# Will this change to a Trainium2 kernel pass its check?

The kernel runs 3 model parts in a row (pe, gru, lumina) on the 8 cores of one Trainium2 chip. It is written with Tile and Bass and kept as a source tree under src/, which a build step joins into one file. The check builds it, runs it in the instruction-level simulator with the race detector on, and compares the outputs with a reference. The source before the change passes.

## The change

~~~diff
--- a/src/common/norm.py
+++ b/src/common/norm.py
@@ -22,13 +22,15 @@
     mean = sb.bank(banks[0])[:, 0:n].unsqueeze(1).broadcast_to([P, chunks, n])
     k.dve.after(k.pe, total)
     k.dve.after(k.dve, x_mark)
-    centred = k.dve.mark(nc.vector.scalar_tensor_tensor(out=c, in0=mean, scalar=-1.0 / width, in1=x, op0=ALU.mult, op1=ALU.add))
+    half, squares, centred = chunks // 2, [], {}
+    for a, b in ((0, half), (half, chunks)):
+        centred[a] = k.dve.mark(
+            nc.vector.scalar_tensor_tensor(out=c[:, a:b], in0=mean[:, a:b], scalar=-1.0 / width, in1=x[:, a:b], op0=ALU.mult, op1=ALU.add)
+        )
     if idle:
         idle(0)
-    k.act.after(k.dve, centred)
-    half = chunks // 2
-    squares = []
     for a, b in ((0, half), (half, chunks)):
+        k.act.after(k.dve, centred[a])
         m = k.act.mark(nc.scalar.activation(out=sq[:, a:b], in_=c[:, a:b], func=ACT.Square))
         squares += [(sq[:, i], k.act, m) for i in range(a, b)]
     total = sums(k, squares, banks[1], n)
@@ -36,7 +38,7 @@
         idle(1)
     m = root(k, banks[1], n, total, width, eps, ln, rstd)
     k.dve.after(k.act, m)
-    k.dve.after(k.dve, centred)
+    k.dve.after(k.dve, centred[half])
     m = k.dve.chain(nc.vector.tensor_mul(c, c, rstd.unsqueeze(1).broadcast_to([P, chunks, n])))
     k.act.after(k.dve, m)
     marks = [(line, affine(k, line, out[:, i], c[:, i], gain(i), bias(i))) for i, line in ((i, (k.dve, k.act)[i % 2]) for i in range(chunks))]
--- a/src/common/softmax.py
+++ b/src/common/softmax.py
@@ -32,8 +32,10 @@
 def score_unit(k, ring, q, keys, n, scale, probs, probs_free):
     nc = k.nc
     u, bank = ring.take(k)
-    ps = k.sb.bank(bank)[:, 0:n]
-    ring.written[u] = k.pe.mark(nc.tensor.matmul(ps, lhsT=keys, rhs=q, start=True, stop=True))
+    ps = k.sb.bank(bank)[:, 0 : len(keys) * n].rearrange("p (t n) -> p t n", n=n)
+    for t, tile in enumerate(keys):
+        inst = nc.tensor.matmul(ps[:, t], lhsT=tile, rhs=q, start=True, stop=True)
+    ring.written[u] = k.pe.mark(inst)
     k.act.after(k.pe, ring.written[u])
     k.act.after(*probs_free)
     ring.read[u] = (k.act, k.act.mark(nc.scalar.activation(out=probs, in_=ps, func=ACT.Exp, scale=scale)))
--- a/src/pe/attention.py
+++ b/src/pe/attention.py
@@ -24,21 +24,26 @@
         mark = k.dve.mark(nc.vector.reduce_max(out=m, in_=sb.pe_m2[:, h, 0:tiles], axis=AXIS.X))
         s.rows[job] = softmax.max_rows(k, m, mark, tiles, s.max_ring, sb.pe_qa[64:65, h, t0 : t0 + n])
     return [lambda t=t, i=i: unit(t, i) for i in range(2) for t in range(tiles)] + [finish]
-def score(k, s, job, t):
+def units_of(job):
+    tiles = 512 // CHUNKS[job[0]][3]
+    return [(job, t, tiles) for t in range(0, TILES, tiles)]
+def score(k, s, job, t, tiles):
     sb, (j, h) = k.sb, job
     _, _, t0, n, _, _ = CHUNKS[j]
     probs = (sb.pe_PT0, sb.pe_PT1)[h]
     if t == 0:
         k.pe.after(k.dve, s.rows[job])
-    free = (k.pe, s.weighed.get((j - 1, h, t)))
-    s.scored[job, t] = softmax.score_unit(k, s.score_ring, sb.pe_qa[:, h, t0 : t0 + n], sb.pe_ka[:, h, t * P : (t + 1) * P], n, SCALE, probs[:, t, 0:n], free)
-def value(k, s, job, t):
+    free = (k.pe, s.weighed.get((j - 1, h, t + tiles - 1)))
+    keys = [sb.pe_ka[:, h, u * P : (u + 1) * P] for u in range(t, t + tiles)]
+    s.scored[job, t] = softmax.score_unit(k, s.score_ring, sb.pe_qa[:, h, t0 : t0 + n], keys, n, SCALE, probs[:, t : t + tiles, 0:n], free)
+def value(k, s, job, t, tiles):
     sb, (j, h) = k.sb, job
     n = CHUNKS[j][3]
     probs = (sb.pe_PT0, sb.pe_PT1)[h]
     if t == 0:
         k.pe.after(k.dve, s.divided.get((j - 1, h)))
-    s.weighed[j, h, t] = softmax.value_unit(k, sb.bank(BANKS_OUT[h])[:, 0:n], sb.pe_va[:, t, h * P : h * P + P], probs[:, t, 0:n], s.scored[job, t], t == 0, t == TILES - 1)
+    for u in range(t, t + tiles):
+        s.weighed[j, h, u] = softmax.value_unit(k, sb.bank(BANKS_OUT[h])[:, 0:n], sb.pe_va[:, u, h * P : h * P + P], probs[:, u, 0:n], s.scored[job, t], u == 0, u == TILES - 1)
 def invert(k, s, job):
     sb, (j, h) = k.sb, job
     n = CHUNKS[j][3]
@@ -72,7 +77,7 @@
     k.pe.after(k.dve, p.values[len(CHUNKS) - 1])
     tables.use(k, tables.ATTENTION)
     maxes = s.maxes
-    units = [(job, t) for job in JOBS for t in range(TILES)]
+    units = [unit for job in JOBS for unit in units_of(job)]
     later = {}
     for _ in range(9 - 4 + LEAD):
         maxes.pop(0)()
@@ -82,9 +87,9 @@
         if maxes:
             maxes.pop(0)()
         if 2 <= i < len(units) + 2:
-            job, t = units[i - 2]
-            value(k, s, job, t)
-            if t == TILES - 1:
+            job, t, tiles = units[i - 2]
+            value(k, s, job, t, tiles)
+            if t + tiles == TILES:
                 later[i + LATER[0]] = lambda job=job: invert(k, s, job)
                 later[i + LATER[1]] = lambda job=job: divide(k, s, job)
         if i in later:
~~~

## Review

The change batches score matmuls of several key tiles into one PSUM bank and one Exp, and splits centring into two halves. This look at src/pe/attention.py, the file with the largest hunks, asks how CHUNKS, the score ring, the waits and the unit loop are set before the change.

~~~text
$ cat -n src/pe/attention.py | sed -n '1,80p'
1	from src.common import banks, softmax, tables
2	from src.common.names import AXIS, P
3	from src.pe.config import CHUNKS, SCALE, TILES
4	PIECES = ((0, 640), (640, 640))
5	BANKS_MAX, BANKS_SCORE, BANKS_OUT = banks.of("max")[::2], banks.of("score"), banks.of("out")
6	JOBS = [(j, h) for j in range(len(CHUNKS)) for h in range(2)]
7	LEAD = 1
8	LATER = (1, 3)
9	class State:
10	    def __init__(self):
11	        self.max_ring, self.score_ring = softmax.Pass(BANKS_MAX), softmax.Pass(BANKS_SCORE)
12	        self.rows, self.scored, self.weighed, self.inverse, self.divided = {}, {}, {}, {}, {}
13	def max_units(k, s, job):
14	    sb, nc = k.sb, k.nc
15	    j, h = job
16	    _, _, t0, n, _, _ = CHUNKS[j]
17	    tiles = n // P
18	    def unit(t, i):
19	        k0, width = PIECES[i]
20	        softmax.max_unit(k, s.max_ring, sb.pe_qa[:, h, t0 + t * P : t0 + (t + 1) * P], sb.pe_ka[:, h], k0, width, sb.pe_m2[:, h, t, i : i + 1])
21	    def finish():
22	        m = sb.pe_m1[:, h, 0:tiles]
23	        k.dve.after(*s.max_ring.read[s.max_ring.count - 1])
24	        mark = k.dve.mark(nc.vector.reduce_max(out=m, in_=sb.pe_m2[:, h, 0:tiles], axis=AXIS.X))
25	        s.rows[job] = softmax.max_rows(k, m, mark, tiles, s.max_ring, sb.pe_qa[64:65, h, t0 : t0 + n])
26	    return [lambda t=t, i=i: unit(t, i) for i in range(2) for t in range(tiles)] + [finish]
27	def score(k, s, job, t):
28	    sb, (j, h) = k.sb, job
29	    _, _, t0, n, _, _ = CHUNKS[j]
30	    probs = (sb.pe_PT0, sb.pe_PT1)[h]
31	    if t == 0:
32	        k.pe.after(k.dve, s.rows[job])
33	    free = (k.pe, s.weighed.get((j - 1, h, t)))
34	    s.scored[job, t] = softmax.score_unit(k, s.score_ring, sb.pe_qa[:, h, t0 : t0 + n], sb.pe_ka[:, h, t * P : (t + 1) * P], n, SCALE, probs[:, t, 0:n], free)
35	def value(k, s, job, t):
36	    sb, (j, h) = k.sb, job
37	    n = CHUNKS[j][3]
38	    probs = (sb.pe_PT0, sb.pe_PT1)[h]
39	    if t == 0:
40	        k.pe.after(k.dve, s.divided.get((j - 1, h)))
41	    s.weighed[j, h, t] = softmax.value_unit(k, sb.bank(BANKS_OUT[h])[:, 0:n], sb.pe_va[:, t, h * P : h * P + P], probs[:, t, 0:n], s.scored[job, t], t == 0, t == TILES - 1)
42	def invert(k, s, job):
43	    sb, (j, h) = k.sb, job
44	    n = CHUNKS[j][3]
45	    mine, sums = softmax.halves(h == 1)
46	    k.act.after(k.pe, s.weighed[j, h, TILES - 1])
47	    k.act.after(k.dve, s.divided.get((j - 1, h)))
48	    k.act.chain(softmax.log(k, sb.pe_ln[mine, 0:n], sb.bank(BANKS_OUT[h])[sums, 0:n]))
49	    s.inverse[job] = k.act.mark(softmax.inverse(k, sb.pe_rl[mine, 0:n], sb.pe_ln[mine, 0:n]))
50	def divide(k, s, job):
51	    sb, (j, h) = k.sb, job
52	    _, _, _, n, each, own = CHUNKS[j]
53	    mine = softmax.halves(h == 1)[0]
54	    src = sb.bank(BANKS_OUT[h])[mine, 0:n].rearrange("p (c w) -> p c w", w=each)
55	    rec = sb.pe_rl[mine, 0:n].rearrange("p (c w) -> p c w", w=each)
56	    k.dve.after(k.act, s.inverse[job])
57	    s.divided[job] = k.dve.mark(k.nc.vector.tensor_mul(sb.pe_mix[mine, :, own : own + each], src, rec))
58	    if h == 1:
59	        k.pool.after(k.dve, s.divided[job])
60	        k.x.scatter(f"mix{j}", sb.pe_mixall[:, :, own : own + each], sb.pe_mix[:, :, own : own + each])
61	def begin(k, p):
62	    s = State()
63	    s.maxes = [call for job in JOBS for call in max_units(k, s, job)]
64	    k.pe.after(k.dve, p.turns[1, 1].done)
65	    k.pe.after(k.pool, p.blank)
66	    for which in range(2):
67	        k.pe.after(k.act, p.raw[2, which])
68	    for _ in range(4):
69	        s.maxes.pop(0)()
70	    return s
71	def run(k, p, s):
72	    k.pe.after(k.dve, p.values[len(CHUNKS) - 1])
73	    tables.use(k, tables.ATTENTION)
74	    maxes = s.maxes
75	    units = [(job, t) for job in JOBS for t in range(TILES)]
76	    later = {}
77	    for _ in range(9 - 4 + LEAD):
78	        maxes.pop(0)()
79	    for i in range(len(units) + 2 + LATER[-1]):
80	        if i < len(units):
~~~

The lines show that score looks up s.rows[job] at t == 0, and the context lines of the diff show that one max call is popped per turn of the unit loop while any is left, so fewer units per job could outrun maxes. The next question, from the CHUNKS and TILES names in units_of, is which chunk widths and tile counts exist and who else uses them, since 512 // n must divide TILES.

~~~text
$ grep -rnE 'CHUNKS|TILES\b|score_unit|value_unit|pe_PT0|pe_m2|pe_ka\b' src
src/pe/first.py:3:from src.pe.config import CHUNKS, TILES, by_block
src/pe/first.py:12:    return k.pool.chain(nc.gpsimd.memset(sb.pe_ka[64:128, :, :], 1.0))
src/pe/first.py:19:    for t in range(TILES + 4):
src/pe/first.py:20:        if t < TILES:
src/pe/first.py:23:        if 0 <= t - 1 < TILES:
src/pe/first.py:25:        if 0 <= t - 2 < TILES:
src/pe/first.py:33:            c = CHUNKS[i]
src/pe/first.py:37:            project.turn(k, p, i, CHUNKS[i], angles.copied)
src/pe/first.py:38:            project.values(k, p, i, CHUNKS[i], marks[i][2], bias)
src/pe/first.py:41:            marks[i] = project.products(k, p, i, CHUNKS[i], [(k.act, n.copied[t - 2]), (k.dve, scaled)])
src/pe/first.py:42:            project.raw(k, p, i, CHUNKS[i][3], marks[i])
src/pe/norm.py:4:from src.pe.config import CHUNKS, EPS, KC
src/pe/norm.py:39:    first, blocks, at, n, _, _ = CHUNKS[min(t // 4, 2)]
src/pe/config.py:5:TILES = TOKENS // P
src/pe/config.py:10:CHUNKS = ((0, 4, 0, 512, 64, 0), (4, 4, 512, 512, 64, 64), (8, 2, 1024, 256, 32, 128))
src/pe/layer.py:9:from src.pe.config import TILES
src/pe/layer.py:15:        self.x = [Batch(tc, f"x{t}") for t in range(TILES)]
src/pe/layer.py:28:    loads.x[TILES - 1].done(k.sp)
src/pe/layer.py:35:        k.stream.push(key, out, in_, [(k.dve, k.norms.rows[TILES - 1])])
src/pe/project.py:3:from src.pe.config import CHUNKS, KC
src/pe/project.py:65:    for which, dst in enumerate((sb.pe_qa, sb.pe_ka)):
src/pe/plan.py:3:X_TILES = W_DN + 45056
src/pe/plan.py:11:    ("pe_x", X_TILES, (P, 10, 1024), BF, "start", "qkv"),
src/pe/plan.py:19:    ("pe_ka", A0 + 34304, (P, 2, 1280), BF, "start", "att"),
src/pe/plan.py:27:    ("pe_PT0", A0, (P, 10, 512), BF, "att", "att"),
src/pe/plan.py:29:    ("pe_m2", A0 + 20480, (P, 2, 4, 2), F32, "att", "att"),
src/pe/attention.py:3:from src.pe.config import CHUNKS, SCALE, TILES
src/pe/attention.py:6:JOBS = [(j, h) for j in range(len(CHUNKS)) for h in range(2)]
src/pe/attention.py:16:    _, _, t0, n, _, _ = CHUNKS[j]
src/pe/attention.py:20:        softmax.max_unit(k, s.max_ring, sb.pe_qa[:, h, t0 + t * P : t0 + (t + 1) * P], sb.pe_ka[:, h], k0, width, sb.pe_m2[:, h, t, i : i + 1])
src/pe/attention.py:24:        mark = k.dve.mark(nc.vector.reduce_max(out=m, in_=sb.pe_m2[:, h, 0:tiles], axis=AXIS.X))
src/pe/attention.py:29:    _, _, t0, n, _, _ = CHUNKS[j]
src/pe/attention.py:30:    probs = (sb.pe_PT0, sb.pe_PT1)[h]
src/pe/attention.py:34:    s.scored[job, t] = softmax.score_unit(k, s.score_ring, sb.pe_qa[:, h, t0 : t0 + n], sb.pe_ka[:, h, t * P : (t + 1) * P], n, SCALE, probs[:, t, 0:n], free)
src/pe/attention.py:37:    n = CHUNKS[j][3]
src/pe/attention.py:38:    probs = (sb.pe_PT0, sb.pe_PT1)[h]
src/pe/attention.py:41:    s.weighed[j, h, t] = softmax.value_unit(k, sb.bank(BANKS_OUT[h])[:, 0:n], sb.pe_va[:, t, h * P : h * P + P], probs[:, t, 0:n], s.scored[job, t], t == 0, t == TILES - 1)
src/pe/attention.py:44:    n = CHUNKS[j][3]
src/pe/attention.py:46:    k.act.after(k.pe, s.weighed[j, h, TILES - 1])
src/pe/attention.py:52:    _, _, _, n, each, own = CHUNKS[j]
(56 lines in all)
~~~

CHUNKS at src/pe/config.py:10 has widths 512, 512 and 256, so units_of gives units of one tile for two chunks and of two tiles for the last, and pe_PT0 holds 10 tiles of 512. This read of the softmax.py hunk's file asks how Pass.take, score_unit, value_unit and their waits work.

~~~text
$ cat -n src/common/softmax.py | sed -n '1,70p'
1	from src.common.names import ACT, AXIS, P
2	class Pass:
3	    def __init__(self, banks):
4	        self.banks, self.count, self.written, self.read = banks, 0, {}, {}
5	    def take(self, k):
6	        u = self.count
7	        self.count += 1
8	        if u >= len(self.banks):
9	            k.pe.after(*self.read[u - len(self.banks)])
10	        return u, self.banks[u % len(self.banks)]
11	def max_unit(k, ring, q, keys, k0, n, out):
12	    nc = k.nc
13	    u, bank = ring.take(k)
14	    ps = k.sb.bank(bank, 2)
15	    for at in range(0, n, 512):
16	        m = min(512, n - at)
17	        inst = nc.tensor.matmul(ps[:, at : at + m], lhsT=q, rhs=keys[:, k0 + at : k0 + at + m], start=True, stop=True)
18	    ring.written[u] = k.pe.mark(inst)
19	    k.dve.after(k.pe, ring.written[u])
20	    ring.read[u] = (k.dve, k.dve.mark(nc.vector.reduce_max(out=out, in_=ps[:, 0:n], axis=AXIS.X)))
21	def max_rows(k, m, mark, count, ring, q_row):
22	    nc = k.nc
23	    u, bank = ring.take(k)
24	    ps = k.sb.bank(bank)[64:65, 0 : count * P]
25	    k.pe.after(k.dve, mark)
26	    for i in range(count):
27	        inst = nc.tensor.matmul(ps[:, i * P : (i + 1) * P], lhsT=m[:, i : i + 1], rhs=k.sb.k_minus[:, :], start=True, stop=True)
28	    ring.written[u] = k.pe.mark(inst)
29	    k.dve.after(k.pe, ring.written[u])
30	    ring.read[u] = (k.dve, k.dve.mark(nc.vector.tensor_copy(q_row, ps)))
31	    return ring.read[u][1]
32	def score_unit(k, ring, q, keys, n, scale, probs, probs_free):
33	    nc = k.nc
34	    u, bank = ring.take(k)
35	    ps = k.sb.bank(bank)[:, 0:n]
36	    ring.written[u] = k.pe.mark(nc.tensor.matmul(ps, lhsT=keys, rhs=q, start=True, stop=True))
37	    k.act.after(k.pe, ring.written[u])
38	    k.act.after(*probs_free)
39	    ring.read[u] = (k.act, k.act.mark(nc.scalar.activation(out=probs, in_=ps, func=ACT.Exp, scale=scale)))
40	    return ring.read[u][1]
41	def value_unit(k, out, values, probs, probs_mark, first, last):
42	    k.pe.after(k.act, probs_mark)
43	    return k.pe.mark(k.nc.tensor.matmul(out, lhsT=values, rhs=probs, start=first, stop=last))
44	def halves(odd):
45	    return (slice(64, 128), slice(0, 64)) if odd else (slice(0, 64), slice(64, 128))
46	def log(k, out, sums):
47	    return k.nc.scalar.activation(out=out, in_=sums, func=ACT.Ln)
48	def inverse(k, out, logs):
49	    return k.nc.scalar.activation(out=out, in_=logs, func=ACT.Exp, scale=-1.0)
~~~

The list cut at 40 lines shows a call of score_unit at src/pe/attention.py:34 and leaves open whether there are others; the change turns its keys argument from one tile into a list. This grep over the whole of src/ asks who calls score_unit and norm.py's root and affine, which the norm.py hunk's context lines use, and where the norm's callers lie.

~~~text
$ grep -rnE 'score_unit|score\(|value\(|\broot\(|norm\.[a-z_]+\(|affine\(|idle|import.*norm' src
src/pe/first.py:2:from src.pe import attention, norm, project
src/pe/first.py:21:            norm.stats(k, n, t, loads.x[t])
src/pe/first.py:22:            norm.rows(k, n, t)
src/pe/first.py:24:            norm.scale(k, n, t - 1)
src/pe/first.py:27:            norm.turn(k, n, t - 2, banks.of("tile"), project.BANK_SPARE, IDLE.get(t, 0))
src/pe/norm.py:30:def turn(k, s, t, banks, spare, idle):
src/pe/norm.py:33:    warm(k, spare, idle)
src/pe/output.py:1:from src.common import banks, norm, vectors
src/pe/output.py:18:def run(k, x_mark, attention, idle):
src/pe/output.py:45:    return norm.feature_norm(
src/pe/output.py:47:        sb.k_eps[:, 0:1], BANKS_NORM, sb.pe_h2[:, :, :], lambda i: vectors.col(k, "pe_g_m", i), lambda i: vectors.col(k, "pe_b_m", i), idle,
src/pe/layer.py:49:    def idle(i):
src/pe/layer.py:57:    h2 = output.run(k, x_mark, s, idle)
src/pe/attention.py:27:def score(k, s, job, t):
src/pe/attention.py:34:    s.scored[job, t] = softmax.score_unit(k, s.score_ring, sb.pe_qa[:, h, t0 : t0 + n], sb.pe_ka[:, h, t * P : (t + 1) * P], n, SCALE, probs[:, t, 0:n], free)
src/pe/attention.py:35:def value(k, s, job, t):
src/pe/attention.py:81:            score(k, s, *units[i])
src/pe/attention.py:86:            value(k, s, job, t)
src/common/norm.py:2:def affine(k, line, out, x, scale, shift):
src/common/norm.py:12:def root(k, bank, n, mark, width, eps, ln, rstd):
src/common/norm.py:19:def feature_norm(k, x, x_mark, parts, c, sq, ln, rstd, chunks, n, width, eps, banks, out, gain, bias, idle=None):
src/common/norm.py:26:    if idle:
src/common/norm.py:27:        idle(0)
src/common/norm.py:35:    if idle:
src/common/norm.py:36:        idle(1)
src/common/norm.py:37:    m = root(k, banks[1], n, total, width, eps, ln, rstd)
src/common/norm.py:42:    marks = [(line, affine(k, line, out[:, i], c[:, i], gain(i), bias(i))) for i, line in ((i, (k.dve, k.act)[i % 2]) for i in range(chunks))]
src/common/norm.py:44:def short_norm(k, x_mark, x, xb, c, sq, ln, rstd, chunks, n, width, eps, banks, out, gain, bias, idle):
src/common/norm.py:49:    idle(0)
src/common/norm.py:56:    idle(1)
src/common/norm.py:57:    m = root(k, banks[1], n, total, width, eps, ln, rstd)
src/common/softmax.py:32:def score_unit(k, ring, q, keys, n, scale, probs, probs_free):
src/lumina/output.py:1:from src.common import banks, norm
src/lumina/output.py:35:    h2 = norm.short_norm(
src/lumina/project.py:1:from src.common import banks, norm, rope, vectors
src/lumina/project.py:29:    m = norm.root(k, BANKS_MEAN[i], TOKENS, mean, 1, sb.k_eps[:, 1:2], sb.l_ln[:, i], sb.l_rs[:, i])
src/lumina/enter.py:1:from src.common import banks, consts, norm, rope
src/lumina/enter.py:62:        marks.append((line, norm.affine(k, line, dst, sb.l_nall[:, :, c % XC], sb.l_g1[:, c : c + 1], mod.vector(k, SHIFT_A, c))))
~~~

score_unit has one caller, at src/pe/attention.py:34, and the file that softmax.py shows has the ring wait in take. feature_norm has one caller, src/pe/output.py:45. Hazards named: bank or tile overlap of c, sq and x; lost waits; idle order; bank capacity. The next question is which tiles feature_norm gets, from that caller.

~~~text
$ cat -n src/pe/output.py | sed -n '1,50p'
1	from src.common import banks, norm, vectors
2	from src.common.names import ALU, P
3	from src.pe.config import EPS, KC, OWN, WIDTH
4	BANKS, BANKS_OWN, BANKS_NORM = banks.of("wo"), banks.of("own"), banks.of("norm")
5	def own_transposed(k, batch, free):
6	    nc, sb = k.nc, k.sb
7	    batch.done(k.pe)
8	    for half in range(2):
9	        ps = sb.bank_bf(BANKS_OWN[half])[:, 0 : 4 * OWN].rearrange("p (k t) -> p k t", k=4)
10	        k.pe.after(*free[half])
11	        for i in range(4):
12	            c = 4 * half + i
13	            nc.tensor.transpose(ps[:, i, 0:P], sb.pe_xo[:, 0, c * P : (c + 1) * P], sb.k_ident[:, :])
14	            inst = nc.tensor.transpose(ps[:, i, P:OWN], sb.pe_xo[0:32, 1, c * P : (c + 1) * P], sb.k_ident[0:32, 0:32])
15	        k.dve.after(k.pe, k.pe.mark(inst))
16	        mark = k.dve.mark(nc.vector.tensor_copy(sb.pe_xT[:, 4 * half : 4 * half + 4], ps))
17	    return mark
18	def run(k, x_mark, attention, idle):
19	    nc, sb = k.nc, k.sb
20	    bias = sb.v_bols[:, :].unsqueeze(2).broadcast_to([P, KC, OWN])
21	    k.dve.after(k.dve, x_mark)
22	    k.dve.after(k.pool, k.cols)
23	    for h in range(2):
24	        k.dve.after(k.pe, attention.weighed[2, h, 9])
25	    added = k.dve.mark(nc.vector.tensor_tensor(out=sb.pe_x2[:, :, :], in0=sb.pe_xT[:, :, :], in1=bias, op=ALU.add))
26	    for j in range(3):
27	        k.x.arrived(k.pe, f"mix{j}")
28	    for i in range(2):
29	        k.stream.wait(k.pe, f"w_o{i}")
30	    k.pe.after(k.dve, x_mark)
31	    read, parts = {}, []
32	    for m in range(KC):
33	        ps = sb.bank(BANKS[m % 4])[:, 0:OWN]
34	        k.pe.after(k.dve, read.get(m - 4))
35	        for r in range(KC):
36	            inst = nc.tensor.matmul(ps, lhsT=sb.w_o[:, r, m * P : (m + 1) * P], rhs=sb.pe_mixall[:, r], start=(r == 0), stop=(r == KC - 1))
37	        k.dve.after(k.pe, k.pe.mark(inst))
38	        k.dve.after(k.dve, added)
39	        read[m] = k.dve.mark(
40	            nc.vector.scalar_tensor_tensor(out=sb.pe_x2[:, m], in0=ps, scalar=vectors.col(k, "pe_ls_a", m), in1=sb.pe_x2[:, m], op0=ALU.mult, op1=ALU.add)
41	        )
42	        k.act.after(k.dve, read[m])
43	        parts.append((sb.pe_x2b[:, m], k.act, k.act.mark(nc.scalar.copy(sb.pe_x2b[:, m], sb.pe_x2[:, m]))))
44	    k.wo_done = k.pe.n
45	    return norm.feature_norm(
46	        k, sb.pe_x2[:, :, :], read[KC - 1], parts, sb.pe_c[:, :, :], sb.pe_sq[:, :, :], sb.pe_rstd[:, 1], sb.pe_rstd[:, 0], KC, OWN, WIDTH,
47	        sb.k_eps[:, 0:1], BANKS_NORM, sb.pe_h2[:, :, :], lambda i: vectors.col(k, "pe_g_m", i), lambda i: vectors.col(k, "pe_b_m", i), idle,
48	    )
~~~

The norm function that output.py calls, feature_norm, lies in src/common/norm.py, where the hunk changes the wait of the Square activations on the centring. This read asks what sums, root and affine wait on, and what x, c, sq, the parts and the banks are ordered by before the change.

~~~text
$ cat -n src/common/norm.py | sed -n '1,64p'
1	from src.common.names import ACT, ALU, P
2	def affine(k, line, out, x, scale, shift):
3	    if line is k.act:
4	        return line.mark(k.nc.scalar.activation(out=out, in_=x, func=ACT.Identity, scale=scale, bias=shift))
5	    return line.mark(k.nc.vector.tensor_scalar(out=out, in0=x, scalar1=scale, scalar2=shift, op0=ALU.mult, op1=ALU.add))
6	def sums(k, parts, bank, n):
7	    ps = k.sb.bank(bank)[:, 0:n]
8	    for i, (part, line, mark) in enumerate(parts):
9	        k.pe.after(line, mark)
10	        inst = k.nc.tensor.matmul(ps, lhsT=k.sb.k_ones[:, :], rhs=part, start=(i == 0), stop=(i == len(parts) - 1))
11	    return k.pe.mark(inst)
12	def root(k, bank, n, mark, width, eps, ln, rstd):
13	    nc = k.nc
14	    k.act.after(k.pe, mark)
15	    m = k.act.mark(nc.scalar.activation(out=ln, in_=k.sb.bank(bank)[:, 0:n], func=ACT.Ln, scale=1.0 / width, bias=eps))
16	    k.act.after(k.act, m)
17	    m = k.act.mark(nc.scalar.activation(out=rstd, in_=ln, func=ACT.Exp, scale=-0.5))
18	    return m
19	def feature_norm(k, x, x_mark, parts, c, sq, ln, rstd, chunks, n, width, eps, banks, out, gain, bias, idle=None):
20	    nc, sb = k.nc, k.sb
21	    total = sums(k, parts, banks[0], n)
22	    mean = sb.bank(banks[0])[:, 0:n].unsqueeze(1).broadcast_to([P, chunks, n])
23	    k.dve.after(k.pe, total)
24	    k.dve.after(k.dve, x_mark)
25	    centred = k.dve.mark(nc.vector.scalar_tensor_tensor(out=c, in0=mean, scalar=-1.0 / width, in1=x, op0=ALU.mult, op1=ALU.add))
26	    if idle:
27	        idle(0)
28	    k.act.after(k.dve, centred)
29	    half = chunks // 2
30	    squares = []
31	    for a, b in ((0, half), (half, chunks)):
32	        m = k.act.mark(nc.scalar.activation(out=sq[:, a:b], in_=c[:, a:b], func=ACT.Square))
33	        squares += [(sq[:, i], k.act, m) for i in range(a, b)]
34	    total = sums(k, squares, banks[1], n)
35	    if idle:
36	        idle(1)
37	    m = root(k, banks[1], n, total, width, eps, ln, rstd)
38	    k.dve.after(k.act, m)
39	    k.dve.after(k.dve, centred)
40	    m = k.dve.chain(nc.vector.tensor_mul(c, c, rstd.unsqueeze(1).broadcast_to([P, chunks, n])))
41	    k.act.after(k.dve, m)
42	    marks = [(line, affine(k, line, out[:, i], c[:, i], gain(i), bias(i))) for i, line in ((i, (k.dve, k.act)[i % 2]) for i in range(chunks))]
43	    return marks[-2:]
44	def short_norm(k, x_mark, x, xb, c, sq, ln, rstd, chunks, n, width, eps, banks, out, gain, bias, idle):
45	    nc, sb = k.nc, k.sb
46	    wide = lambda column: column.unsqueeze(2).broadcast_to([P, chunks, n])
47	    row = lambda ap: ap.unsqueeze(1).broadcast_to([P, chunks, n])
48	    total = sums(k, [(xb[:, i], k.dve, x_mark - 1) for i in range(chunks)], banks[0], n)
49	    idle(0)
50	    k.dve.after(k.pe, total)
51	    k.dve.after(k.dve, x_mark)
52	    centred = k.dve.chain(nc.vector.scalar_tensor_tensor(out=c, in0=row(sb.bank(banks[0])[:, 0:n]), scalar=-1.0 / width, in1=x, op0=ALU.mult, op1=ALU.add))
53	    k.act.after(k.dve, centred)
54	    squared = k.act.mark(nc.scalar.activation(out=sq, in_=c, func=ACT.Square))
55	    total = sums(k, [(sq[:, i], k.act, squared) for i in range(chunks)], banks[1], n)
56	    idle(1)
57	    m = root(k, banks[1], n, total, width, eps, ln, rstd)
58	    k.dve.after(k.act, squared)
59	    k.dve.chain(nc.vector.tensor_mul(c, c, wide(gain)))
60	    k.dve.after(k.act, m)
61	    k.dve.chain(nc.vector.tensor_mul(c, c, row(rstd)))
62	    return k.dve.mark(nc.vector.tensor_add(out, c, wide(bias)))
~~~

The grep showed pe_PT0, pe_m2 and pe_ka placed by offsets in src/pe/plan.py, and feature_norm's tiles come from the same tree. This read asks where the attention tiles and the norm's tiles are placed, which of them share bytes, and between which phases each of them lives.

~~~text
$ cat -n src/pe/plan.py | sed -n '1,60p'
1	from src.common.names import BF, F32, P
2	W_QKV, W_O, W_UP, W_DN, A0 = 4096, 10240, 26624, 92160, 157696
3	X_TILES = W_DN + 45056
4	DN_HEAD = 16
5	ROWS = (
6	    ("w_qkv", W_QKV, (P, 3, 8, P), BF, "start", "qkv"),
7	    ("w_o", W_O, (P, 8, 1024), BF, "start", "wo"),
8	    ("w_up", W_UP, (P, 8, 8, 512), BF, "start", "up"),
9	    ("w_dn", W_DN, (P, DN_HEAD, 1024), BF, "start", "down"),
10	    ("w_dn_tail", W_DN + DN_HEAD * 2048, (P, 32 - DN_HEAD, 1024), BF, "att", "down"),
11	    ("pe_x", X_TILES, (P, 10, 1024), BF, "start", "qkv"),
12	    ("pe_hT", A0, (P, 8, 1280), BF, "start", "qkv"),
13	    ("pe_hn", W_DN + 32768, (P, 4, 1024), BF, "start", "qkv"),
14	    ("pe_qb", A0 + 24576, (P, 2, 512), BF, "start", "qkv"),
15	    ("pe_t1", A0 + 26624, (P, 2, 512), BF, "start", "qkv"),
16	    ("pe_t2", W_DN + 40960, (P, 2, 512), BF, "start", "qkv"),
17	    ("pe_cvb", A0 + 28672, (P, P), F32, "start", "qkv"),
18	    ("pe_qa", A0 + 29184, (P, 2, 1280), BF, "start", "att"),
19	    ("pe_ka", A0 + 34304, (P, 2, 1280), BF, "start", "att"),
20	    ("pe_va", A0 + 39424, (P, 10, 256), BF, "start", "att"),
21	    ("pe_cosT", A0 + 44544, (P, 1280), BF, "start", "qkv"),
22	    ("pe_sinT", A0 + 47104, (P, 1280), BF, "start", "qkv"),
23	    ("pe_mixall", A0 + 49664, (P, 8, 160), BF, "start", "wo"),
24	    ("v_bqkv", A0 + 53504, (1, 3, P), BF, "start", "qkv"),
25	    ("pe_angn", A0 + 52224, (P, 2, 10, 32), BF, "start", "qkv"),
26	    ("pe_angx", W_DN + 43008, (P, 8, 2, 32, 2), BF, "start", "qkv"),
27	    ("pe_PT0", A0, (P, 10, 512), BF, "att", "att"),
28	    ("pe_PT1", A0 + 10240, (P, 10, 512), BF, "att", "att"),
29	    ("pe_m2", A0 + 20480, (P, 2, 4, 2), F32, "att", "att"),
30	    ("pe_m1", A0 + 20608, (P, 2, 4), BF, "att", "att"),
31	    ("pe_ln", A0 + 20672, (P, 512), F32, "att", "att"),
32	    ("pe_rl", A0 + 22720, (P, 512), F32, "att", "att"),
33	    ("pe_mix", A0 + 24768, (P, 8, 160), BF, "att", "wo"),
34	    ("pe_xo", A0 + 44544, (P, 2, 1024), BF, "att", "att"),
35	    ("pe_xT", A0 + 52224, (P, 8, 160), BF, "att", "wo"),
36	    ("pe_x2", A0, (P, 8, 160), F32, "wo", "down"),
37	    ("pe_x2b", A0 + 5120, (P, 8, 160), BF, "wo", "wo"),
38	    ("pe_c", A0 + 7680, (P, 8, 160), F32, "wo", "wo"),
39	    ("pe_sq", A0 + 12800, (P, 8, 160), BF, "wo", "wo"),
40	    ("pe_h2", A0 + 15360, (P, 8, 160), BF, "wo", "up"),
41	    ("pe_rstd", A0 + 17920, (P, 2, 160), F32, "wo", "wo"),
42	    ("pe_hid", A0 + 29184, (P, 32, 160), BF, "up", "down"),
43	    ("pe_y0", A0 + 19200, (P, 8, 160), BF, "down", "l_wo"),
44	    ("pe_y0n", A0 + 21760, (P, 2, 1024), BF, "down", "gru_out"),
45	)
~~~

The plan puts pe_x2, pe_x2b, pe_c, pe_sq and pe_h2 at separate offsets, and output.py:23-24 waits on weighed[2, h, 9] for the PT bytes below them. output.py:10 waits on a free argument for the own banks. The grep placed idle in src/pe/layer.py at line 49; this read asks what free holds there.

~~~text
$ cat -n src/pe/layer.py | sed -n '10,70p'
10	class Loads:
11	    def __init__(self, k):
12	        tc = k.tc
13	        self.early, self.late, self.consts, self.qkv = (Batch(tc, n) for n in ("early", "late", "consts", "qkv"))
14	        self.angles, self.own = Batch(tc, "angles"), Batch(tc, "own")
15	        self.x = [Batch(tc, f"x{t}") for t in range(TILES)]
16	def start(k):
17	    loads = Loads(k)
18	    load.x_tiles(k, loads.x)
19	    consts.load(k, loads.consts)
20	    load.projection_weights(k, loads.qkv)
21	    vectors.load_early(k, loads.early)
22	    load.angles(k, loads.angles)
23	    vectors.load_late(k, loads.late)
24	    return loads
25	def run(k):
26	    nc, sb = k.nc, k.sb
27	    loads = start(k)
28	    loads.x[TILES - 1].done(k.sp)
29	    for key, out, in_ in (*load.output_weights(k), *load.up_weights(k), *load.down_weights(k)[:4]):
30	        k.stream.push(key, out, in_)
31	    projected, s = first.run(k, loads)
32	    k.sp.after(k.dve, projected.turns[2, 1].done)
33	    load.own_rows(k, loads.own)
34	    for key, out, in_ in load.down_weights(k)[4:]:
35	        k.stream.push(key, out, in_, [(k.dve, k.norms.rows[TILES - 1])])
36	    for key, out, in_ in lumina_load.mod_weights(k)[:1]:
37	        k.stream.push(key, out, in_, [(k.pe, projected.last)])
38	    k.pe.after(k.act, projected.angles)
39	    k.cols = vectors.turn(k, loads.late, project.BANK_SPARE)
40	    silu = mod.condition(k, (k.pool, k.cols))
41	    attention.run(k, projected, s)
42	    warm(k, attention.BANKS_SCORE[1], 12)
43	    mod_loads = lumina_load.mod_weights(k)
44	    k.x.arrived(k.sp, "mix2")
45	    for (key, out, in_), free in zip(mod_loads[1:3], ((k.pe, s.weighed[2, 1, 9]), (k.dve, s.divided[2, 1]))):
46	        k.stream.push(key, out, in_, [free])
47	    x_mark = output.own_transposed(k, loads.own, (s.max_ring.read[s.max_ring.count - 1],) * 2)
48	    k.stream.push(*mod_loads[3], [(k.dve, x_mark)])
49	    def idle(i):
50	        if i == 0:
51	            k.pe.after(k.dve, s.divided[2, 1])
52	            mod.columns(k, silu, (6, 7))
53	            warm(k, banks.of("warm_wo"), 4)
54	        else:
55	            k.mod = mod.columns(k, silu, (0, 1, 2, 3, 4, 5, 8))
56	            warm(k, banks.of("warm_wo"), 4)
57	    h2 = output.run(k, x_mark, s, idle)
58	    tables.use(k, tables.GELU)
59	    act, x2_mark = mlp.up(k, h2, (mod.BANK, mod.send(k, k.mod, h2)))
60	    tables.use(k, tables.GATES)
61	    for line in (k.act, k.dve):
62	        k.x.departed(line, k.x.sent)
63	    gru_layer.prefetch(k)
64	    lumina_layer.prefetch_early(k)
65	    entry = gru_layer.Entry(k, gru_layer.small_loads(k, [(k.pe, k.wo_done)]))
66	    return mlp.down(k, act, x2_mark, entry.chunk), entry
~~~

The attention and output files take their PSUM banks by name from banks.of, the rings of softmax.py are handed theirs by the caller, and the ring wait in softmax.py:8-10 depends on how many banks the score name has. This grep over the banks file asks which bank numbers each name has, so that sharing between score, own, max, out and wo shows.

~~~text
$ grep -rnE . src/common/banks.py
1:from src.common.stages import STAGES
2:ROWS = (
3:    ("tile", (0, 1), "start", "qkv", ()),
4:    ("q", (2,), "start", "qkv", ()),
5:    ("k", (3,), "start", "qkv", ()),
6:    ("pair", (4, 5), "start", "qkv", ()),
7:    ("v", (6,), "start", "qkv", ()),
8:    ("spare", (7,), "start", "qkv", ()),
9:    ("max", (0, 1, 2, 3), "qkv", "att", ("tile", "q", "k")),
10:    ("score", (4, 5), "att", "att", ()),
11:    ("out", (6, 7), "att", "att", ()),
12:    ("own", (2, 3), "wo", "wo", ()),
13:    ("wo", (0, 1, 2, 3), "wo", "wo", ("own",)),
14:    ("norm", (4, 5), "wo", "wo", ()),
15:    ("mod", (7,), "wo", "up", ()),
16:    ("warm_wo", (6,), "wo", "wo", ()),
17:    ("up", (0, 1, 2, 3, 6, 7, 4, 5), "up", "up", ("mod",)),
18:    ("down", (0, 1, 2, 3), "down", "down", ()),
19:    ("rows0", (4, 7), "gru_out", "gru_out", ()),
20:    ("gate_a", (0, 1), "gru", "gru", ()),
21:    ("gate_b", (2, 3), "gru", "gru", ()),
22:    ("state", (5, 6), "down", "gru", ()),
23:    ("warm_gru", (7,), "gru", "gru", ()),
24:    ("rows1_late", (0, 1), "gru_out", "gru_out", ()),
25:    ("rows1_early", (3, 4), "l_wo", "l_wo", ()),
26:    ("turn_x", (5,), "gru_out", "l_in", ()),
27:    ("turn_n", (6,), "gru_out", "l_in", ()),
28:    ("angles", (7,), "l_in", "l_in", ()),
29:    ("warm_in", (2,), "l_in", "l_in", ()),
30:    ("pack", (0, 1, 2), "l_qkv", "l_qkv", ()),
31:    ("mean", (3, 4, 5), "l_qkv", "l_qkv", ()),
32:    ("l_v", (6, 7), "l_qkv", "l_qkv", ()),
33:    ("l_score", (0, 1, 2), "l_att", "l_att", ()),
34:    ("l_max", (3, 4, 5), "l_att", "l_att", ()),
35:    ("l_out", (3, 4, 5), "l_att", "l_att", ("l_max",)),
36:    ("l_row", (6,), "l_att", "l_att", ()),
37:    ("warm_att", (7,), "l_att", "l_att", ()),
38:    ("part", (0, 1, 2, 6), "l_wo", "l_wo", ()),
39:    ("sum", (7,), "l_wo", "l_wo", ()),
40:    ("l_norm", (3, 4), "l_wo", "l_wo", ("rows1_early",)),
(59 lines in all)
~~~

src/pe/layer.py:42 warms score bank 5 after attention and line 47 frees the own banks by max_ring's last read; the banks file gives score (4, 5) and out (6, 7). The marks and waits of the changed lines go through k.pe, k.act and k.dve. This grep asks where mark, after, chain, warm and bank are defined.

~~~text
$ grep -rnE 'def (mark|after|chain|warm|bank|bank_bf|use|columns)\b|^class |increment|then_inc|wait_ge|sem_clear' src
src/main.py:11:class Kern:
src/pe/norm.py:5:class Norm:
src/pe/layer.py:10:class Loads:
src/pe/project.py:29:class Chunks:
src/pe/attention.py:9:class State:
src/gru/layer.py:16:class Entry:
src/gru/steps.py:8:class Steps:
src/common/warm.py:1:def warm(k, bank, count):
src/common/arena.py:16:class Arena:
src/common/arena.py:31:    def bank(self, first, count=1):
src/common/arena.py:33:    def bank_bf(self, first, count=1):
src/common/sections.py:14:            line.e.nop().then_inc(fin, 1)
src/common/lines.py:1:class Line:
src/common/lines.py:7:    def mark(self, inst):
src/common/lines.py:8:        inst.then_inc(self.sem, 1)
src/common/lines.py:11:    def chain(self, inst):
src/common/lines.py:15:    def after(self, line, value):
src/common/lines.py:17:            self.e.wait_ge(line.sem, value)
src/common/lines.py:19:class Batch:
src/common/lines.py:23:        engine.dma_start(out=out, in_=in_).then_inc(self.sem, 16)
src/common/lines.py:28:            line.e.wait_ge(self.sem, self.n)
src/common/stream.py:2:class Stream:
src/common/stream.py:11:            self.sp.e.wait_ge(self.sems[lane], 16 * (i // LANES))
src/common/stream.py:14:        self.sp.e.dma_start(out=out, in_=in_).then_inc(self.sems[lane], 16)
src/common/stream.py:22:            line.e.wait_ge(self.sems[lane], value)
src/common/tables.py:5:def use(k, name):
src/common/results.py:3:class Rows:
src/common/results.py:18:        line.e.nop().then_inc(self.got, 1)
src/common/rope.py:2:class Tables:
src/common/rope.py:25:class Turn:
src/common/exchange.py:1:class Exchange:
src/common/exchange.py:21:            line.e.wait_ge(sem, value)
src/common/exchange.py:25:            line.e.wait_ge(self.left, sent)
src/common/softmax.py:2:class Pass:
src/build.py:43:class Module:
src/lumina/layer.py:12:class Angles:
src/lumina/mod.py:27:def columns(k, silu, blocks):
~~~

The grep put mark, after and chain in src/common/lines.py, with one increment per mark, and bank in src/common/arena.py line 31. This read of lines.py asks whether after waits with an unconditional wait_ge, whether marks count up per engine, and whether a missing free value is skipped.

~~~text
$ cat -n src/common/lines.py | sed -n '1,30p'
1	class Line:
2	    def __init__(self, tc, engine, name):
3	        self.e, self.name = engine, name
4	        self.sem = tc.alloc_semaphore(f"line_{name}")
5	        self.n = 0
6	        self.seen = {}
7	    def mark(self, inst):
8	        inst.then_inc(self.sem, 1)
9	        self.n += 1
10	        return self.n
11	    def chain(self, inst):
12	        value = self.mark(inst)
13	        self.after(self, value)
14	        return value
15	    def after(self, line, value):
16	        if value and self.seen.get(line.name, 0) < value:
17	            self.e.wait_ge(line.sem, value)
18	            self.seen[line.name] = value
19	class Batch:
20	    def __init__(self, tc, name):
21	        self.name, self.sem, self.n = name, tc.alloc_semaphore(f"batch_{name}"), 0
22	    def load(self, engine, out, in_):
23	        engine.dma_start(out=out, in_=in_).then_inc(self.sem, 16)
24	        self.n += 16
25	        return self
26	    def done(self, line):
27	        if line.seen.get(self.name, 0) < self.n:
28	            line.e.wait_ge(self.sem, self.n)
29	            line.seen[self.name] = self.n
~~~

The grep put bank in src/common/arena.py at line 31. The change writes two score tiles of 256 columns in one bank, 4 or 5, and slices a broadcast mean from bank 4, the first of the norm banks. This read asks how wide one bank view is and of which type, since len(keys) * n reaches 512 columns.

~~~text
$ cat -n src/common/arena.py | sed -n '1,45p'
1	from src.common.names import BF, F32, P
2	from src.common.stages import STAGES
3	FIRST, END = 16512, 229344
4	BANK = 512
5	WIDTH = {BF: 2, F32: 4}
6	def row_bytes(shape, dtype):
7	    n = WIDTH[dtype]
8	    for d in shape[1:]:
9	        n *= d
10	    return n
11	def clash(a, b):
12	    (_, at_a, shape_a, type_a, from_a, to_a), (_, at_b, shape_b, type_b, from_b, to_b) = a, b
13	    bytes_meet = at_a < at_b + row_bytes(shape_b, type_b) and at_b < at_a + row_bytes(shape_a, type_a)
14	    stage = STAGES.index
15	    return bytes_meet and stage(from_a) <= stage(to_b) and stage(from_b) <= stage(to_a)
16	class Arena:
17	    def __init__(self, nc, rows):
18	        self.rows = list(rows)
19	        for i, a in enumerate(self.rows):
20	            assert a[1] % 32 == 0 and FIRST + a[1] + row_bytes(a[2], a[3]) <= END, a
21	            for b in self.rows[:i]:
22	                assert not clash(a, b), (a, b)
23	        self._whole = {}
24	        for name, at, shape, dtype, _, _ in self.rows:
25	            self._whole[name] = nc.alloc_sbuf_tensor_at(name, list(shape), dtype, offset=FIRST + at)
26	            setattr(self, name, self._whole[name])
27	        self._psum = nc.alloc_psum_tensor("psum_banks", [P, 8 * BANK], F32)
28	    def whole(self, names):
29	        shapes = {name: shape for name, _, shape, _, _, _ in self.rows}
30	        return [*(self._whole[n][tuple(slice(None) for _ in shapes[n])] for n in names), self._psum[:, :]]
31	    def bank(self, first, count=1):
32	        return self._psum[:, first * BANK : (first + count) * BANK]
33	    def bank_bf(self, first, count=1):
34	        return self.bank(first, count).bitcast(BF)
~~~

lines.py:15-18 shows that after emits wait_ge on a rising per-engine count and skips a missing value; arena.py:4, 27 and 31-32 show a bank of 512 F32 columns. The trace takes up the bank capacity, the reuse of the score banks and of probs, and the tiles of the norm; it does not take up the idle order. Still open is whether the library accepts a slice of the broadcast mean. The question for the run is whether the build and race detector accept both changes.

## Verdict

1. The change gives the width-256 chunk two score tiles per bank and one Exp (five units per job), and splits the centring in two. 2. Capacity: 2 * 256 = 512 columns, the bank size at arena.py:4; score banks 4 and 5 are apart from max and out in banks.py:9-11. 3. Bank reuse: take (softmax.py:8-9) still waits for the Exp two units back; the mark sits on the last matmul of the unit, as in max_unit. 4. Overwrite of probs: the old wait was weighed[j-1, h, t]; the new one names tile t + tiles - 1, a later PE mark, and lines.py counts rise, so both tiles are covered. weighed[2, h, 9] is still set for output.py:24 and layer.py:45. 5. Unit order: 46 max calls, 10 popped before the loop; job (2, 1) starts at i = 45, after all 46. Values of (2, 0) start at i = 42, after divide of (1, 0) at 34; values of (2, 1) at 47, after divide of (1, 1) at 44. No cycle appears. 6. Norm: each Square reads the half its mark covers; pe_x2, pe_c and pe_sq lie apart (plan.py:36-39), and the multiply waits for centred[half], the later count. 7. Warm-up on bank 5 (layer.py:42) follows values that waited for the last Exp. 8. The risk that weighs most is early bank or probs reuse; it is closed. Open: library handling of the sliced broadcast, likely accepted.

Forecast: passes.

## The check

~~~text
tile_stack_pe_gru_lumina.py: 46 modules, 1815 lines
Relative error of output 0 in the simulator: 2.944e-03
Relative error of output 1 in the simulator: 3.911e-03
Relative error of output 2 in the simulator: 4.374e-03
1 passed
~~~

## What the pass rests on

The changed kernel passed, so the build accepts the slice of the broadcast mean that was left open. The order that carries the batched scores is the mark on the last matmul of a unit. The question for this run is whether the check reports a race when that mark sits on the first matmul instead.

In score_unit the mark on the last matmul is what the Exp on k.act waits for through ring.written[u]. For the chunk of width 256 a unit has two matmuls into one bank and one Exp that reads both halves. With the mark on the first matmul, nothing orders the second matmul's write before the Exp's read of columns 256 to 511. Those columns were written earlier through the same PSUM tensor, so the fault should be a data race and not an uninitialized read.

~~~diff
--- a/src/common/softmax.py
+++ b/src/common/softmax.py
@@ -35,7 +35,8 @@
     ps = k.sb.bank(bank)[:, 0 : len(keys) * n].rearrange("p (t n) -> p t n", n=n)
     for t, tile in enumerate(keys):
         inst = nc.tensor.matmul(ps[:, t], lhsT=tile, rhs=q, start=True, stop=True)
-    ring.written[u] = k.pe.mark(inst)
+        if t == 0:
+            ring.written[u] = k.pe.mark(inst)
     k.act.after(k.pe, ring.written[u])
     k.act.after(*probs_free)
     ring.read[u] = (k.act, k.act.mark(nc.scalar.activation(out=probs, in_=ps, func=ACT.Exp, scale=scale)))
~~~

Data race: the race detector likely stops the run with a RaceCondition on psum_banks, in bank 4 or 5, between the second score matmul on PE and the Exp on ACT.

~~~text
tile_stack_pe_gru_lumina.py: 46 modules, 1816 lines
E   concourse.bass_interp.WorkerRaceCondition: Worker process crashed during simulation: 1 (exit code 1), 2 (exit code 1), 3 (exit code 1), 4 (exit code 1), 5 (exit code 1), 6 (exit code 1), 7 (exit code 1), 8 (exit code 1)
E   Worker 1 raised bass_rust.PsumBankConflict: PSUM bank conflict (core 0): Activation READ(psum_banks) and the earlier PE WRITE(psum_banks) both use PSUM bank 4, partitions 0-31, and nothing orders them: the earlier instruction is PE instruction #463 and engine Activation is only synchronized with PE instructions through #462. Two engines may not access one 2048-byte PSUM bank within the same 32-partition quadrant at the same time, reads included and whether or not their bytes overlap (here partitions 0-127 on PE and 0-127 on Activation): the bank is one single-ported RAM per partition and the hardware does not arbitrate. On trn2 the NEFF runs to completion and NRT reports TRAINIUM_NC_ERROR_TYPE_PSUM_COLLISION (NRT_EXEC_COMPLETED_WITH_ERR, code 1004), a colliding read can return corrupted data and a colliding Activation or DVE write is mostly dropped; measured for every pairing of a PE write, an Activation read or write and a DVE read or write in one block, clean across quadrants and across banks. Order the two with a semaphore wait, or put them on different banks. (neuron-cc's sch
E   Prior Instruction I-1341 :  PE Matmult out=[dt.float32@psum_banks_set+2304:[[4096, 128], [1, 256]]] in=[dt.bfloat16@timed_kernel/pe_qa_128_set+1024:[[2560, 128], [1, 256]], dt.bfloat16@timed_kernel/pe_ka_129_set+128:[[2560, 128], [1, 128]]] start_tensor_calc=True stop_tensor_calc=True tile_size=(128, 128) tile_position=(0, 0)  layer=timed_kernel
E   Current Instruction I-1343 : ACT Activation wait:S[line_pe]>=156 out=[dt.bfloat16@timed_kernel/pe_PT0_137_set:[[5120, 128], [512, 2], [1, 256]]] in=[dt.float32@psum_banks_set+2048:[[4096, 128], [1, 512]], 0, 0.125, 0] func=ActivationFunctionType.Exp  update:S[line_act]++1 layer=timed_kernel
E   Prior WRITE AP: PhysicalAccessPattern(ap=[[4096, 128], [1, 256]], offset=2304, dtype=dt.float32, dynamic_ap_info=None, memref='psum_banks', memsetref='psum_banks_set', shape_register=None, bass_ap=None)
E   Current READ AP: PhysicalAccessPattern(ap=[[4096, 128], [1, 512]], offset=2048, dtype=dt.float32, dynamic_ap_info=None, memref='psum_banks', memsetref='psum_banks_set', shape_register=None, bass_ap=None)
E   Prior Instruction Traceback:
E     File "test_sim_stack_pe_gru_lumina.py", line 1161, in test_tile_stack_pe_gru_lumina
E       _rtest()
E     File "test_sim_stack_pe_gru_lumina.py", line 867, in test_tile_stack_pe_gru_lumina
E       _ret = tile_stack_pe_gru_lumina_kernel(tc, ins, outs)
E     File "src/main.py:35, in tile_stack_pe_gru_lumina_kernel
E       schedule__run(k)
E     File "src/schedule.py:12, in schedule__run
E       schedule__stages(k)
E     File "src/schedule.py:17, in schedule__stages
E       y, entry = pe_layer__run(k)
E     File "src/pe/layer.py:41, in pe_layer__run
E       pe_attention__run(k, projected, s)
E     File "src/pe/attention.py:86, in pe_attention__run
E       pe_attention__score(k, s, *units[i])
E     File "src/pe/attention.py:38, in pe_attention__score
E       s.scored[job, t] = common_softmax__score_unit(k, s.score_ring, sb.pe_qa[:, h, t0 : t0 + n], keys, n, pe_config__SCALE, probs[:, t : t + tiles, 0:n], free)
E     File "src/common/softmax.py:37, in common_softmax__score_unit
E       inst = nc.tensor.matmul(ps[:, t], lhsT=tile, rhs=q, start=True, stop=True)
E   Current Instruction Traceback:
E     File "test_sim_stack_pe_gru_lumina.py", line 1161, in test_tile_stack_pe_gru_lumina
E       _rtest()
E     File "test_sim_stack_pe_gru_lumina.py", line 867, in test_tile_stack_pe_gru_lumina
E       _ret = tile_stack_pe_gru_lumina_kernel(tc, ins, outs)
E     File "src/main.py:35, in tile_stack_pe_gru_lumina_kernel
E       schedule__run(k)
E     File "src/schedule.py:12, in schedule__run
E       schedule__stages(k)
E     File "src/schedule.py:17, in schedule__stages
E       y, entry = pe_layer__run(k)
E     File "src/pe/layer.py:41, in pe_layer__run
E       pe_attention__run(k, projected, s)
E     File "src/pe/attention.py:86, in pe_attention__run
E       pe_attention__score(k, s, *units[i])
...
E       s.scored[job, t] = common_softmax__score_unit(k, s.score_ring, sb.pe_qa[:, h, t0 : t0 + n], keys, n, pe_config__SCALE, probs[:, t : t + tiles, 0:n], free)
E     File "src/common/softmax.py:42, in common_softmax__score_unit
E       ring.read[u] = (k.act, k.act.mark(nc.scalar.activation(out=probs, in_=ps, func=common_names__ACT.Exp, scale=scale)))
E   (The other workers' errors are in this exception's `raised`, and on stderr.)
1 failed
~~~

## Why

In src/common/softmax.py, score_unit marks the last matmul of a unit, and k.act waits for ring.written[u] on line_pe before the Exp reads the bank. In the width-256 chunk that wait covers both score matmuls, and the changed kernel passed. With the mark moved to the first matmul, the check failed with PsumBankConflict on bank 4: PE instruction #463 wrote columns 256 to 511 and the Exp read columns 0 to 511, while Activation was synchronized with PE only through #462. The runs do not isolate the probs_free wait, the ring's reuse wait or the split centring in src/common/norm.py.

In these runs, an Exp that waited for its unit's last score matmul held, and one whose wait stopped at an earlier matmul of the unit failed.

Read before the verdict: src/pe/attention.py:1-80, src/common/softmax.py:1-70, src/pe/output.py:1-50, src/common/norm.py:1-64, src/pe/plan.py:1-60, src/pe/layer.py:10-70, src/common/lines.py:1-30, src/common/arena.py:1-45.
